# Will this change to a Trainium2 kernel pass its check?

The kernel runs 3 model parts in a row (internlm, longf, tinymoe) on the 8 cores of one Trainium2 chip. It is written with Tile and Bass and kept as a source tree under src/, which a build step joins into one file. The check builds it, runs it in the instruction-level simulator with the race detector on, and compares the outputs with a reference. The source before the change passes.

## The change

~~~diff
--- a/src/longf/handover.py
+++ b/src/longf/handover.py
@@ -20,8 +20,13 @@
         g.wait_ge(getattr(s, f"x2r{l}"), X_IN)
     l, lo = divmod(LOCAL_TOKEN[me], 128)
     g.tensor_copy(t.lown, t.lx[:, l, :, lo : lo + 64]).then_inc(s.xl, 1)
-def out_sp(k, arm):
-    k.nc.sync.wait_ge(*((k.s.pc, 2) if rank(arm) < MATES else (k.s.yb0, 2)))
+def part_out_sp(k):
+    k.nc.sync.wait_ge(k.s.pc, 2)
+def halo_out_sp(k):
+    k.nc.sync.wait_ge(k.s.ld, 1)
+    k.nc.sync.wait_ge(k.s.la, 1)
+def out_sp(k):
+    k.nc.sync.wait_ge(k.s.yb0, 2)
 def sent_sp(k):
     k.nc.sync.wait_ge(k.s.x2s, X_OUT)
     k.nc.sync.wait_ge(k.s.x2hs, HALO)
--- a/src/longf/plan.py
+++ b/src/longf/plan.py
@@ -38,7 +38,7 @@
 def load_rows(k, name, lo=0, hi=6):
     dst, source = {"wo2": (k.t.wo2, "w_o"), "wu": (k.t.wu, "w_up"), "wd": (k.t.wd, "w_down")}[name]
     src = k.ins["longf_" + source].rearrange("(c p) n -> p c n", p=128)
-    if lo == 0:
+    if name not in k.stream.numbers:
         k.stream.book(name, 6)
     for c in range(lo, hi):
         k.stream.start(k.stream.numbers[name][c], dst[:, c], src[:, c], SHORT)
--- a/src/order/experts.py
+++ b/src/order/experts.py
@@ -4,8 +4,7 @@
 from src.tinymoe import down, enter, experts, plan, reduce
 def sp(k):
     k.stream.window = 4
-    plan.load_parts(k, 7, 3, 6)
-    plan.load_pieces(k, 8, 15)
+    plan.load_pieces(k, 9, 15)
 def pe(k):
     enter.spread_pe(k)
     warm.pe(k, 2, 1)
--- a/src/order/longf.py
+++ b/src/order/longf.py
@@ -1,32 +1,20 @@
-from src.common import stream
-from src.common.routes import IDS, rank
+from src.common.routes import IDS
 from src.internlm import gather
 from src.internlm import output as first
-from src.internlm.config import MATES
 from src.longf import attend, handover, plan, scatter
 from src.tinymoe import gates
 from src.tinymoe import plan as mplan
 def sp(k):
     k.stream.window = 2
     small = plan.small(k) + mplan.small(k)
-    for c in range(10):
+    for c in range(12):
         plan.load_rows(k, *(("wo2", c, c + 1) if c < 6 else ("wu", c - 6, c - 5)))
-        for part in small[c : c + 1] if c < 7 else small[2 * c - 7 : 2 * c - 5]:
+        for part in small[c : c + 1] if c < 11 else small[c:]:
             k.stream.start(*part)
-    k.stream.book("piece1", 6)
-    for arm in k.nc.sync.switch_core_id(n=IDS):
-        k.stream.window = 2
-        plan.load_rows(k, "wu", 4, 6)
-        mplan.load_parts(k, 1, 0, 2 if rank(arm) < MATES else 4)
-        handover.out_sp(k, arm)
-        k.stream.window = stream.RING
-        if rank(arm) < MATES:
-            mplan.load_parts(k, 1, 2, 4)
-    mplan.load_parts(k, 1, 4, 6)
-    plan.load_rows(k, "wd")
-    mplan.load_parts(k, 2, 0, 2)
-    k.stream.window = 2
-    mplan.load_parts(k, 2, 2, 3)
+    mplan.run(k, *(
+        [(1, 0, 2), handover.part_out_sp, "full", (1, 2, 6), ("wd", 0, 6), "slow", (2, 0, 1)],
+        [(1, 0, 1), handover.halo_out_sp, "full", (1, 1, 6), handover.out_sp, ("wd", 0, 6), (2, 0, 6), (3, 0, 2), "slow", (3, 2, 4)],
+    ))
 def pe(k):
     fill = [(b, lo, lo + 4) for b in range(4) for lo in (0, 4)]
     steps = {"s": attend.scores_pe, "t": attend.turn_pe, "o": attend.mix_pe}
--- a/src/order/mlp.py
+++ b/src/order/mlp.py
@@ -1,4 +1,4 @@
-from src.common import stream, warm
+from src.common import warm
 from src.common.routes import IDS, rank
 from src.internlm import deliver
 from src.internlm import output as first
@@ -8,17 +8,13 @@
 from src.tinymoe import plan as mplan
 from src.tinymoe.config import SOURCES
 def sp(k):
-    load = mplan.load_parts
-    for pause, full, slow in (
-        (scatter.out_sp, [(2, 3, 6), (3, 0, 3)], [(3, 3, 4)]),
-        (mlp.out_sp, [(3, 4, 6), (4, 0, 6), (5, 0, 6)], [(6, 0, 3)]),
-        (parts.out_sp, [(6, 3, 6)], [(7, 0, 3)]),
-    ):
-        pause(k)
-        for k.stream.window, todo in ((stream.RING, full), (2, slow)):
-            for part in todo:
-                load(k, *part)
-    enter.sent_sp(k, (0, 1, 2))
+    mix, rows, part = scatter.out_sp, mlp.out_sp, parts.out_sp
+    mplan.run(k, *(
+        [mix, "full", (2, 1, 6), (3, 0, 4), "slow", (3, 4, 5), rows, "full", (3, 5, 6), (4, 0, 6), (5, 0, 6), (6, 0, 6), "slow", (7, 0, 2),
+         part, "full", (7, 2, 6), (8, 0, 2), "slow", (8, 2, 3), enter.sent_sp, "full", (8, 3, 6)],
+        [mix, "full", (3, 4, 6), (4, 0, 6), "slow", (5, 0, 1), rows, "full", (5, 1, 6), (6, 0, 6), (7, 0, 5), "slow", (7, 5, 6), (8, 0, 1),
+         part, "full", (8, 1, 6)],
+    ))
 def pe(k):
     output.begin_pe(k)
     first.rest_begin_pe(k, False)
@@ -54,7 +50,7 @@
             enter.spread_scale_pe(k)
         if rank(arm) < MATES:
             deliver.pe(k)
-        warm.pe(k, 14 if rank(arm) < MATES else 6, 5)
+        warm.pe(k, 6, 5)
 def act(k):
     output.act(k)
     k.nc.scalar.preload_act_table_set("gelu_apprx_tanh_and_others")
--- a/src/tinymoe/enter.py
+++ b/src/tinymoe/enter.py
@@ -41,10 +41,8 @@
     k.nc.vector.wait_ge(k.s.hw, 1)
     k.nc.vector.wait_ge(k.s.hp, 2)
     k.nc.vector.tensor_tensor(k.t.hown, k.t.picked, scales(k).unsqueeze(1).to_broadcast([64, CHUNKS, ROWS]), ALU.mult).then_inc(k.s.hw, 1)
-def sent_sp(k, cores):
-    for arm in k.nc.sync.switch_core_id(n=IDS):
-        if rank(arm) in cores:
-            k.nc.sync.wait_ge(k.s.hw, 2)
+def sent_sp(k):
+    k.nc.sync.wait_ge(k.s.hw, 2)
 def send(k, arm):
     g, t, s, me = k.nc.gpsimd, k.t, k.s, rank(arm)
     if me < SOURCES:
--- a/src/tinymoe/plan.py
+++ b/src/tinymoe/plan.py
@@ -1,9 +1,11 @@
 from src.common.arena import LAST, R1, R2, R4, SLOTS
-from src.common.stream import SHORT
+from src.common.routes import IDS, rank
+from src.common.stream import RING, SHORT
 from src.common.types import BF, F32
-from src.internlm.config import MIX_OUT, PART_OUT, TILES, UNITS
+from src.internlm.config import MATES, MIX_OUT, PART_OUT, TILES, UNITS
 from src.internlm.norm import there
 from src.longf.config import X_OUT
+from src.longf.plan import load_rows
 from src.tinymoe.config import CHUNKS, PIECES
 PLACES = {
     "h": (R1 + 41600, (128, 3, 12, 32), BF), "y2": (R2 + 28288, (96, 1536), BF), "part": (R2 + 3712, (128, 12, 96), BF),
@@ -48,4 +50,22 @@
 def load_pieces(k, lo, hi):
     for j in range(lo, hi):
         load_parts(k, j, 0, CHUNKS)
+def run(k, *halves):
+    for j in dict.fromkeys(j for half in halves for j, *_ in (step for step in half if isinstance(step, tuple))):
+        if isinstance(j, int) and f"piece{j}" not in k.stream.numbers:
+            k.stream.book(f"piece{j}", len(parts_of(k, j)))
+        elif not isinstance(j, int) and j not in k.stream.numbers:
+            k.stream.book(j, 6)
+    window = k.stream.window
+    for arm in k.nc.sync.switch_core_id(n=IDS):
+        k.stream.window = window
+        for step in halves[rank(arm) // MATES]:
+            if step == "full":
+                k.stream.window = RING
+            elif step == "slow":
+                k.stream.window = 2
+            elif isinstance(step, tuple):
+                (load_parts if isinstance(step[0], int) else load_rows)(k, *step)
+            else:
+                step(k)
 
~~~

## Review

The change regroups weight loads on the sync queue, some of them earlier, and splits them per half of the cores. Which waits does load_parts in src/tinymoe/plan.py already make?

~~~text
$ cat -n src/tinymoe/plan.py | sed -n '1,50p'
1	from src.common.arena import LAST, R1, R2, R4, SLOTS
2	from src.common.stream import SHORT
3	from src.common.types import BF, F32
4	from src.internlm.config import MIX_OUT, PART_OUT, TILES, UNITS
5	from src.internlm.norm import there
6	from src.longf.config import X_OUT
7	from src.tinymoe.config import CHUNKS, PIECES
8	PLACES = {
9	    "h": (R1 + 41600, (128, 3, 12, 32), BF), "y2": (R2 + 28288, (96, 1536), BF), "part": (R2 + 3712, (128, 12, 96), BF),
10	    "sg": (R2 + 19072, (128, 2, 4, 96), F32), "hid3": (R2 + 12928, (128, 2, 4, 96), BF),
11	    "got": (R4, (128, 8, 96), BF), "goth": (R4 + 1536, (64, 8, 96), BF), "gm": (R4 + 6400, (128, 12), BF), "gt": (R4 + 6432, (96, 5), BF),
12	    "gtf": (R4 + 6464, (96, 5), F32), "gb": (R4 + 6496, (128, 5, 96), F32), "xn": (R4 + 8416, (128, 384), BF), "hown": (R4 + 9184, (64, 12, 32), BF), "hx": (R2 + 32128, (64, 3, 12, 32), BF),
13	    "tb": (R4 + 9952, (96, 192), BF), "onesf": (LAST, (64, 64), F32), "pickr": (LAST + 256, (64, 32), F32), "picked": (LAST + 384, (64, 12, 32), BF), "diag": (R2 + 19072, (96, 5, 96), BF),
14	    **{f"piece{j}": (SLOTS[j % len(SLOTS)], (128, 4, 1536) if kind == "down" else (128, 12, 512), BF) for j, (kind, _) in enumerate(PIECES)},
15	}
16	LOCAL = "gp gq rq xs hp hw hr hs mg mu sl sb hd dw yy pd pa sm su".split()
17	REMOTE = [*(f"x5r{r}" for r in range(3)), "x6r0", "x6r1", "x7r"]
18	SENT = ["x5s", "x6s", "x7s"]
19	EARLY = 9
20	def room(k, j):
21	    s = k.s
22	    if j >= len(SLOTS):
23	        return [(s.mg, 1), (s.mu, 1), (s.mg, 2)][j - len(SLOTS) : j - len(SLOTS) + 1]
24	    zone_a = [(s.tx, 2 * TILES), (s.sq, there(TILES - 1)), (s.acc, TILES)]
25	    units = [(s.pv, UNITS)]
26	    sends = [(s.nt, 2), (s.x1s, MIX_OUT), (s.x1ps, PART_OUT), (s.x2s, X_OUT)]
27	    return [[(s.tx, 6), (s.sq, 9)], [], zone_a, zone_a, units, units, [(s.lo, 1)], [(s.oo, 3)], [(s.oo, 3)], [(s.up, 3)], [(s.dn, 2), (s.yp, 2)], sends][j]
28	def small(k):
29	    parts = [(k.t.gt, k.ins["tinymoe_gates"][:]), (k.t.gm, k.ins["tinymoe_g_m"].rearrange("(p c) -> p c", c=CHUNKS))]
30	    return [(*k.stream.book(name, 1), *part) for name, part in zip(("gates", "gm"), parts)]
31	def parts_of(k, j):
32	    kind, e = PIECES[j]
33	    dst, src = getattr(k.t, f"piece{j}"), k.ins["tinymoe_w_" + kind][e]
34	    if kind == "down":
35	        src, step = src.rearrange("(f p) n -> p f n", p=128), 1
36	    else:
37	        src, step = src.rearrange("(p c) n -> p c n", c=CHUNKS), 2 if j < EARLY else 4
38	    return [(dst[:, c : c + step], src[:, c : c + step]) for c in range(0, dst.shape[1], step)]
39	def load_parts(k, j, lo, hi):
40	    name, parts = f"piece{j}", parts_of(k, j)
41	    if lo == 0:
42	        for sem, value in room(k, j):
43	            k.nc.sync.wait_ge(sem, value)
44	        if name not in k.stream.numbers:
45	            k.stream.book(name, len(parts))
46	    for n, part in list(zip(k.stream.numbers[name], parts))[lo:hi]:
47	        k.stream.start(n, *part, SHORT if j < EARLY else None)
48	def load_pieces(k, lo, hi):
49	    for j in range(lo, hi):
50	        load_parts(k, j, 0, CHUNKS)
~~~

src/tinymoe/plan.py holds the load machinery beside src/common/stream.py, which it imports. How does the stream number its transfers, what does its window limit, and does book depend on the order of starts?

~~~text
$ cat -n src/common/stream.py | sed -n '1,31p'
1	from math import prod
2	RING, SHORT, BIG = 16, 1024, 2**15
3	class Stream:
4	    def __init__(self, nc, tc):
5	        self.nc, self.ring = nc, [tc.alloc_semaphore(f"ring{n}") for n in range(RING)]
6	        self.numbers, self.next, self.window, self.big = {}, 0, RING, set()
7	    def book(self, name, count):
8	        assert name not in self.numbers, name
9	        self.numbers[name] = range(self.next, self.next + count)
10	        self.next += count
11	        return self.numbers[name]
12	    def start(self, n, dst, src, cut=None):
13	        if n >= RING:
14	            self.there(self.nc.sync, n - RING)
15	        if prod(dst.shape) >= BIG:
16	            earlier = sorted(m for m in self.big if m < n)
17	            if self.window < RING and len(earlier) >= self.window:
18	                self.there(self.nc.sync, earlier[-self.window])
19	            self.big.add(n)
20	        self.nc.sync.dma_start(dst, src, max_dma_last_dim=cut).then_inc(self.ring[n % RING], 16)
21	    def load(self, name, *parts, cut=None):
22	        for n, (dst, src) in zip(self.book(name, len(parts)), parts):
23	            self.start(n, dst, src, cut)
24	    def wait(self, engine, *names):
25	        for name in names:
26	            for part in range(len(self.numbers[name])):
27	                self.wait_part(engine, name, part)
28	    def wait_part(self, engine, name, part):
29	        self.there(engine, self.numbers[name][part])
30	    def there(self, engine, n):
31	        engine.wait_ge(self.ring[n % RING], 16 * (n // RING + 1))
~~~

Numbers follow booking, start(n) waits for n-16, and room waits fire where lo is 0. Hazards named: ring order per half, early pieces over live tiles, room waits before an out_sp, and hw reaching 2 on every rank of the first half. What adds to hw in enter.py?

~~~text
$ cat -n src/tinymoe/enter.py | sed -n '1,68p'
1	from src.common import root
2	from src.common.consts import REP
3	from src.common.exchange import send_all
4	from src.common.routes import IDS, NEAR, order, rank
5	from src.common.types import ACT, ALU
6	from src.tinymoe.config import CHUNKS, HALF, ROWS, ROWS_IN, SOURCES
7	def squares_act(k):
8	    k.nc.scalar.wait_ge(k.s.yb, 1)
9	    k.nc.scalar.activation(k.t.xn, k.t.y1b, ACT.Square, accum_out=k.t.ln[:, 4:5]).then_inc(k.s.rq, 1)
10	def pair_pe(k):
11	    k.nc.tensor.wait_ge(k.s.rq, 1)
12	    k.nc.tensor.wait_ge(k.s.yb, 1)
13	    k.nc.tensor.matmul(k.bank[4][:, 388:389], k.t.pair, k.t.ln[:, 4:5], start=True, stop=True).then_inc(k.s.rq, 1)
14	def rms_act(k):
15	    t, rq = k.t, k.s.rq
16	    k.nc.scalar.wait_ge(rq, 2)
17	    root.act(k, rq, 2, k.bank[4][:, 388:389], t.ln[:, 5:6], t.ln[:, 6:7], 1.0 / HALF, t.eps6)
18	def pick_pe(k):
19	    pe, t = k.nc.tensor, k.t
20	    pe.wait_ge(k.s.dd, 2)
21	    pe.wait_ge(k.s.yb, 1)
22	    columns = t.y1b.rearrange("r (q c) -> r c q", c=CHUNKS)
23	    for c in range(CHUNKS):
24	        for h in range(2):
25	            out = k.bank[7][32 * h : 32 * h + 32, ROWS * c : ROWS * c + ROWS]
26	            last = pe.matmul(out, columns[:, c], t.pick[:, ROWS * h : ROWS * h + ROWS], start=True, stop=True, skip_group_check=True)
27	    last.then_inc(k.s.hp, 1)
28	def scale_dve(k):
29	    k.nc.vector.wait_ge(k.s.rq, 4)
30	    k.nc.vector.tensor_scalar(k.t.pickr, k.t.pick[0:64, 0:ROWS], k.t.ln[0:64, 6:7], None, ALU.mult).then_inc(k.s.xs, 1)
31	def scales(k):
32	    return k.bank[4][0:64, 392 : 392 + ROWS]
33	def spread_scale_pe(k):
34	    k.nc.tensor.wait_ge(k.s.xs, 1)
35	    k.nc.tensor.matmul(scales(k), k.t.onesf, k.t.pickr, start=True, stop=True).then_inc(k.s.hp, 1)
36	    k.nc.tensor.wait_ge(k.s.hw, 2)
37	def picked_dve(k):
38	    k.nc.vector.wait_ge(k.s.hp, 1)
39	    k.nc.vector.tensor_copy(k.t.picked.rearrange("p c t -> p (c t)"), k.bank[7][0:64, 0 : ROWS * CHUNKS]).then_inc(k.s.hw, 1)
40	def scaled_dve(k):
41	    k.nc.vector.wait_ge(k.s.hw, 1)
42	    k.nc.vector.wait_ge(k.s.hp, 2)
43	    k.nc.vector.tensor_tensor(k.t.hown, k.t.picked, scales(k).unsqueeze(1).to_broadcast([64, CHUNKS, ROWS]), ALU.mult).then_inc(k.s.hw, 1)
44	def sent_sp(k, cores):
45	    for arm in k.nc.sync.switch_core_id(n=IDS):
46	        if rank(arm) in cores:
47	            k.nc.sync.wait_ge(k.s.hw, 2)
48	def send(k, arm):
49	    g, t, s, me = k.nc.gpsimd, k.t, k.s, rank(arm)
50	    if me < SOURCES:
51	        g.wait_ge(s.hw, 2)
52	        send_all(g, arm, {peer: [(t.hx[:, me], t.hown, 0)] for peer in order(me)}, getattr(s, f"x5r{me}"), s.x5s, NEAR)
53	def spread_pe(k):
54	    pe, t, s = k.nc.tensor, k.t, k.s
55	    pe.wait_ge(s.con, REP)
56	    pe.wait_ge(s.ge, 3)
57	    pe.wait_ge(s.yb, 1)
58	    pe.wait_ge(s.dd, 2)
59	    for r in range(SOURCES):
60	        pe.wait_ge(getattr(s, f"x5r{r}"), ROWS_IN)
61	        pe.matmul(k.bank[5 + r][:, 0 : ROWS * CHUNKS], t.rep[0:64, :], t.hx[:, r], start=True, stop=True).then_inc(s.hr, 1)
62	def gain_dve(k):
63	    dve, t = k.nc.vector, k.t
64	    k.stream.wait(dve, "gm")
65	    for r in range(SOURCES):
66	        dve.wait_ge(k.s.hr, r + 1)
67	        rows = k.bank[5 + r][:, 0 : ROWS * CHUNKS].rearrange("p (c t) -> p c t", c=CHUNKS)
68	        dve.tensor_tensor(t.h[:, r], rows, t.gm.unsqueeze(2).to_broadcast([128, CHUNKS, ROWS]), ALU.mult).then_inc(k.s.hs, 1)
~~~

Which order do the engines follow in the mlp stage, and where do the three out_sp waits and the hw steps stand for each half?

~~~text
$ cat -n src/order/mlp.py | sed -n '1,80p'
1	from src.common import stream, warm
2	from src.common.routes import IDS, rank
3	from src.internlm import deliver
4	from src.internlm import output as first
5	from src.internlm.config import MATES
6	from src.longf import finish, mlp, output, parts, scatter
7	from src.tinymoe import enter, gates
8	from src.tinymoe import plan as mplan
9	from src.tinymoe.config import SOURCES
10	def sp(k):
11	    load = mplan.load_parts
12	    for pause, full, slow in (
13	        (scatter.out_sp, [(2, 3, 6), (3, 0, 3)], [(3, 3, 4)]),
14	        (mlp.out_sp, [(3, 4, 6), (4, 0, 6), (5, 0, 6)], [(6, 0, 3)]),
15	        (parts.out_sp, [(6, 3, 6)], [(7, 0, 3)]),
16	    ):
17	        pause(k)
18	        for k.stream.window, todo in ((stream.RING, full), (2, slow)):
19	            for part in todo:
20	                load(k, *part)
21	    enter.sent_sp(k, (0, 1, 2))
22	def pe(k):
23	    output.begin_pe(k)
24	    first.rest_begin_pe(k, False)
25	    for b in (2, 3):
26	        first.rest_pe(k, False, b, 0, 8)
27	    gates.pe(k)
28	    output.pe(k)
29	    output.pair_pe(k)
30	    first.rest_begin_pe(k, True)
31	    first.rest_pe(k, True, 2, 0, 4)
32	    mlp.turn_pe(k)
33	    first.rest_pe(k, True, 2, 4, 8)
34	    first.rest_pe(k, True, 3, 0, 8)
35	    warm.pe(k, 4, 5)
36	    for arm in k.nc.tensor.switch_core_id(n=IDS):
37	        if rank(arm) >= MATES:
38	            deliver.pe(k, behind=False)
39	    warm.pe(k, 8, 5)
40	    for q in range(3):
41	        mlp.up_pe(k, q)
42	    for tile in range(2):
43	        for q in range(3):
44	            mlp.down_pe(k, tile, q)
45	    for arm in k.nc.tensor.switch_core_id(n=IDS):
46	        parts.begin_pe(k)
47	        warm.pe(k, 3, 5)
48	        parts.add_pe(k)
49	        finish.pe(k)
50	        if rank(arm) < SOURCES:
51	            warm.pe(k, 4, 5)
52	            enter.pick_pe(k)
53	            enter.pair_pe(k)
54	            enter.spread_scale_pe(k)
55	        if rank(arm) < MATES:
56	            deliver.pe(k)
57	        warm.pe(k, 14 if rank(arm) < MATES else 6, 5)
58	def act(k):
59	    output.act(k)
60	    k.nc.scalar.preload_act_table_set("gelu_apprx_tanh_and_others")
61	    for arm in k.nc.scalar.switch_core_id(n=IDS):
62	        if rank(arm) >= MATES:
63	            deliver.act(k)
64	    for q in range(3):
65	        mlp.gelu_act(k, q)
66	    k.nc.scalar.preload_act_table_set("natural_log_exp_and_others")
67	    for tile in range(2):
68	        parts.copy(k, tile, k.nc.scalar)
69	    for arm in k.nc.scalar.switch_core_id(n=IDS):
70	        finish.act(k)
71	        if rank(arm) < SOURCES:
72	            enter.squares_act(k)
73	            enter.rms_act(k)
74	        if rank(arm) < MATES:
75	            deliver.act(k)
76	def dve(k):
77	    first.rest_dve(k, False)
78	    gates.dve(k)
79	    output.dve(k)
80	    mlp.turned_dve(k)
~~~

The changed waits name ld, la, pc, yb0 and hw; room in src/tinymoe/plan.py names pv, lo and oo among others. Which lines of src/ increment or wait on ld, la, pc, yb0, lo, oo, hw and pv?

~~~text
$ grep -rnE 's\.(ld|la|pc|yb0|lo|oo|hw|pv)\b' src
src/tinymoe/plan.py:25:    units = [(s.pv, UNITS)]
src/tinymoe/plan.py:27:    return [[(s.tx, 6), (s.sq, 9)], [], zone_a, zone_a, units, units, [(s.lo, 1)], [(s.oo, 3)], [(s.oo, 3)], [(s.up, 3)], [(s.dn, 2), (s.yp, 2)], sends][j]
src/tinymoe/enter.py:36:    k.nc.tensor.wait_ge(k.s.hw, 2)
src/tinymoe/enter.py:39:    k.nc.vector.tensor_copy(k.t.picked.rearrange("p c t -> p (c t)"), k.bank[7][0:64, 0 : ROWS * CHUNKS]).then_inc(k.s.hw, 1)
src/tinymoe/enter.py:41:    k.nc.vector.wait_ge(k.s.hw, 1)
src/tinymoe/enter.py:43:    k.nc.vector.tensor_tensor(k.t.hown, k.t.picked, scales(k).unsqueeze(1).to_broadcast([64, CHUNKS, ROWS]), ALU.mult).then_inc(k.s.hw, 1)
src/tinymoe/enter.py:47:            k.nc.sync.wait_ge(k.s.hw, 2)
src/tinymoe/enter.py:51:        g.wait_ge(s.hw, 2)
src/internlm/output.py:25:    k.nc.vector.tensor_copy(k.t.pf[:, j, 0:2].rearrange("p b t -> p (b t)"), k.bank[bank][:, 0:256]).then_inc(k.s.pc, 1)
src/internlm/output.py:28:    k.nc.vector.tensor_copy(k.t.yT[:, j, 0:2].rearrange("p b t -> p (b t)"), k.bank[bank][:, 0:256]).then_inc(k.s.yb0, 1)
src/internlm/output.py:33:        for sem, value in ((s.te, UNITS), (s.pc, 2), (s.yb0, 2)):
src/internlm/output.py:39:            last.then_inc(s.oo, 1)
src/internlm/output.py:55:        last.then_inc(k.s.oo, 1)
src/internlm/output.py:58:    dve.wait_ge(k.s.oo, 1)
src/internlm/output.py:63:    dve.wait_ge(k.s.oo, 3 if own else 2)
src/internlm/gather.py:17:    k.nc.gpsimd.wait_ge(k.s.pc, j + 1)
src/common/softmax.py:49:        engine.wait_ge(k.s.pv, u - 1)
src/common/softmax.py:59:    accumulate(pe, mix, ((v, weights[:, 128 * j : 128 * j + 128]) for j, v in enumerate(values))).then_inc(k.s.pv, 1)
src/common/softmax.py:61:    engine.wait_ge(k.s.pv, u + 1)
src/order/attention.py:90:    attend.scores_pe(k, 9, [(s.pc, 1)])
src/order/attention.py:101:    lproject.pe(k, 0, 0, (s.yb0, 2))
src/order/attention.py:116:    output.next_pe(k, 0, 5, [(s.pc, 1)])
src/order/attention.py:124:    lproject.pe(k, 0, 1, (s.yb0, 1))
src/longf/handover.py:7:    g.wait_ge(s.yb0, j + 1)
src/longf/handover.py:13:    g.wait_ge(s.ld, n)
src/longf/handover.py:14:    g.wait_ge(s.la, n)
src/longf/handover.py:24:    k.nc.sync.wait_ge(*((k.s.pc, 2) if rank(arm) < MATES else (k.s.yb0, 2)))
src/longf/output.py:26:    last.then_inc(s.lo, 1)
src/longf/output.py:32:    dve.wait_ge(s.lo, 1)
src/longf/project.py:36:    dve.tensor_scalar(t.q[0:64, 1, here], acc[0:64, 128:256], SCALE, None, ALU.mult).then_inc(k.s.ld, 1)
src/longf/project.py:41:    a.copy(t.vv[:, l], acc[:, 128:320]).then_inc(k.s.la, 1)
src/longf/attend.py:12:        free = [(k.s.ld, 2), (k.s.la, 2), (k.s.con, RANKED)]
~~~

enter.py shows hw rising in picked_dve and scaled_dve at lines 39 and 43, and the PE feeds them at order/mlp.py line 50 under rank below SOURCES. For which ranks does the vector queue run these two steps, and does another rank then wait for hw?

~~~text
$ cat -n src/order/mlp.py | sed -n '76,104p'
76	def dve(k):
77	    first.rest_dve(k, False)
78	    gates.dve(k)
79	    output.dve(k)
80	    mlp.turned_dve(k)
81	    first.rest_dve(k, True)
82	    output.rest_dve(k)
83	    for tile in range(2):
84	        parts.copy(k, tile, k.nc.vector)
85	    for arm in k.nc.vector.switch_core_id(n=IDS):
86	        finish.dve(k)
87	        if rank(arm) < SOURCES:
88	            enter.picked_dve(k)
89	            enter.scale_dve(k)
90	            enter.scaled_dve(k)
91	def pool(k):
92	    mlp.share_pool(k)
93	    for arm in k.nc.gpsimd.switch_core_id(n=IDS):
94	        first_half = rank(arm) < MATES
95	        if not first_half:
96	            first.add_pool(k)
97	            deliver.send_all(k, arm)
98	        for tile in range(2):
99	            parts.send(k, arm, tile)
100	        if first_half:
101	            first.add_pool(k)
102	            enter.send(k, arm)
103	            deliver.send_all(k, arm)
104	PROGRAMS = (sp, pool, pe, act, dve)
~~~

enter.sent_sp loses its core list and would run for the whole first half of ranks. Which values do SOURCES and MATES have in src/?

~~~text
$ grep -rnE '(SOURCES|MATES|UNITS|IDS|TILES|X_OUT|HALO|PIECES|CHUNKS|LOCAL_TILE|RANKED|MIX_OUT|PART_OUT)\b.* = |def (rank|order|there)|^PIECES|return .*NEAR' src
src/tinymoe/config.py:3:CHUNKS = 12
src/tinymoe/config.py:5:SOURCES, ROWS = 3, 32
src/tinymoe/config.py:11:PIECES = [("gate", 0), ("up", 0), ("gate", 1), ("up", 1), ("down", 0), ("gate", 2), ("up", 2), ("down", 1),
src/internlm/norm.py:7:def there(i):
src/internlm/config.py:2:TILES = 5
src/internlm/config.py:3:CHUNKS = 16
src/internlm/config.py:6:UNITS = TILES * GROUP
src/internlm/config.py:8:MATES, OWN = 4, 2
src/internlm/config.py:12:HEAD_CHUNKS = 8
src/internlm/config.py:14:MIX_IN, MIX_OUT = 4 * 4, 5 * 16
src/internlm/config.py:15:PART_IN, PART_OUT = 8, 4 * 8
src/common/stream.py:30:    def there(self, engine, n):
src/common/routes.py:4:IDS = 128
src/common/routes.py:7:def rank(arm):
src/common/routes.py:12:def order(me):
src/common/routes.py:22:    return pid, rid, mask & NEAR if mask == ALL else mask
src/common/consts.py:14:EPS, CAUSAL, PAIR, RANKED, REP = 4, 8, 12, 18, 20
src/longf/config.py:2:CHUNKS = 6
src/longf/config.py:4:MATES = 4
src/longf/config.py:9:UNITS = 6
src/longf/config.py:11:LOCAL_TILE = ({1: 0, 2: 1}, {4: 0, 3: 1})
src/longf/config.py:14:X_IN, X_OUT, HALO = 4 * 4, 2 * 16, 8
src/longf/config.py:15:MIX_IN, MIX_OUT = 4, 4 * 4
src/longf/config.py:17:PART_IN, PART_OUT = 8, 2 * 2 * 8
~~~

The new sync order changes the experts stage too. Which sync steps follow, and which engines consume the pieces there?

~~~text
$ cat -n src/order/experts.py | sed -n '1,38p'
1	from src.common import warm
2	from src.internlm import deliver
3	from src.longf import finish
4	from src.tinymoe import down, enter, experts, plan, reduce
5	def sp(k):
6	    k.stream.window = 4
7	    plan.load_parts(k, 7, 3, 6)
8	    plan.load_pieces(k, 8, 15)
9	def pe(k):
10	    enter.spread_pe(k)
11	    warm.pe(k, 2, 1)
12	    for e in range(5):
13	        experts.pe(k, "gate", e)
14	        experts.pe(k, "up", e)
15	        if e:
16	            down.pe(k, e - 1)
17	    down.pe(k, 4)
18	    warm.pe(k, 7, 3)
19	    reduce.sum_pe(k)
20	def act(k):
21	    k.nc.scalar.preload_act_table_set("silu_and_others")
22	    for e in range(5):
23	        experts.silu_act(k, e)
24	    for n in (1, 3):
25	        reduce.copy(k, n, k.nc.scalar)
26	def dve(k):
27	    enter.gain_dve(k)
28	    for e in range(5):
29	        experts.hidden_dve(k, e)
30	    for n in (0, 2):
31	        reduce.copy(k, n, k.nc.vector)
32	    reduce.sum_dve(k)
33	def pool(k):
34	    finish.pool(k)
35	    reduce.scatter_pool(k)
36	    reduce.finish_pool(k)
37	PROGRAMS = (sp, pool, pe, act, dve)
38	ARRIVAL, LAST = (deliver.arrived_sp,), (deliver.rest_sp, finish.arrived_sp)
~~~

order/mlp.py lines 85 to 90 run picked_dve and scaled_dve under rank below SOURCES, and SOURCES is 3 while MATES is 4, so rank 3 would wait for hw without them. Does anything else in src/ name hw or call these two steps?

~~~text
$ grep -rnE '\bhw\b|picked_dve|scaled_dve|sent_sp|sem_clear|clear' src
src/tinymoe/plan.py:16:LOCAL = "gp gq rq xs hp hw hr hs mg mu sl sb hd dw yy pd pa sm su".split()
src/tinymoe/enter.py:36:    k.nc.tensor.wait_ge(k.s.hw, 2)
src/tinymoe/enter.py:37:def picked_dve(k):
src/tinymoe/enter.py:39:    k.nc.vector.tensor_copy(k.t.picked.rearrange("p c t -> p (c t)"), k.bank[7][0:64, 0 : ROWS * CHUNKS]).then_inc(k.s.hw, 1)
src/tinymoe/enter.py:40:def scaled_dve(k):
src/tinymoe/enter.py:41:    k.nc.vector.wait_ge(k.s.hw, 1)
src/tinymoe/enter.py:43:    k.nc.vector.tensor_tensor(k.t.hown, k.t.picked, scales(k).unsqueeze(1).to_broadcast([64, CHUNKS, ROWS]), ALU.mult).then_inc(k.s.hw, 1)
src/tinymoe/enter.py:44:def sent_sp(k, cores):
src/tinymoe/enter.py:47:            k.nc.sync.wait_ge(k.s.hw, 2)
src/tinymoe/enter.py:51:        g.wait_ge(s.hw, 2)
src/main.py:19:    k.t.used.clear()
src/order/mlp.py:21:    enter.sent_sp(k, (0, 1, 2))
src/order/mlp.py:88:            enter.picked_dve(k)
src/order/mlp.py:90:            enter.scaled_dve(k)
src/longf/handover.py:25:def sent_sp(k):
~~~

Pieces 7 and 8 wait for oo of 3 and now start before the later sync waits. What precedes the third oo step in src/internlm/output.py, and which tiles does the matmul read?

~~~text
$ cat -n src/internlm/output.py | sed -n '16,72p'
16	        last = accumulate(pe, out, chunks(k, slot, b), new=b == 0 and not own, done=not own)
17	    if not own:
18	        last.then_inc(s.pp, 1)
19	def add_pe(k, j, bank):
20	    k.nc.tensor.wait_ge(getattr(k.s, f"x1p{j}"), PART_IN)
21	    part = k.t.pr[:, j, 0:2].rearrange("p b t -> p (b t)")
22	    k.nc.tensor.matmul(k.bank[bank][:, 0:256], k.t.ident, part, start=False, stop=True, skip_group_check=True).then_inc(k.s.ob, 1)
23	def part_dve(k, j, bank):
24	    k.nc.vector.wait_ge(k.s.pp, j + 1)
25	    k.nc.vector.tensor_copy(k.t.pf[:, j, 0:2].rearrange("p b t -> p (b t)"), k.bank[bank][:, 0:256]).then_inc(k.s.pc, 1)
26	def next_dve(k, j, bank):
27	    k.nc.vector.wait_ge(k.s.ob, j + 1)
28	    k.nc.vector.tensor_copy(k.t.yT[:, j, 0:2].rearrange("p b t -> p (b t)"), k.bank[bank][:, 0:256]).then_inc(k.s.yb0, 1)
29	def first_pe(k, b, lo, hi):
30	    pe, t, s, y = k.nc.tensor, k.t, k.s, k.bank[1].rearrange("p (b t) -> p b t", b=BLOCKS)
31	    if b == lo == 0:
32	        pe.wait_ge(getattr(s, f"x1t{TILE0}"), MIX_IN)
33	        for sem, value in ((s.te, UNITS), (s.pc, 2), (s.yb0, 2)):
34	            pe.wait_ge(sem, value)
35	    accumulate(pe, y[:, b], chunks(k, TILE0, b)[lo:hi], new=b == lo == 0, done=False)
36	    if hi == HEAD_CHUNKS:
37	        last = pe.matmul(y[:, b, 0:FIRST], block(t.xo0, b), t.ident[0:FIRST, 0:FIRST], start=False, stop=b == BLOCKS - 1, skip_group_check=True)
38	        if b == BLOCKS - 1:
39	            last.then_inc(s.oo, 1)
40	def rest_block(k, b):
41	    return k.bank[1][:, 256 * (b - 2) : 256 * (b - 1)]
42	def rest_begin_pe(k, own):
43	    pe, t, s = k.nc.tensor, k.t, k.s
44	    pe.wait_ge(s.ys, 2 if own else 1)
45	    for b in (2, 3) if own else ():
46	        for j in range(OWN):
47	            out = rest_block(k, b)[:, 128 * j : 128 * j + 128]
48	            pe.matmul(out, block(t.xo[:, j], b), t.ident, start=b == 2 and j == 0, stop=False, skip_group_check=True)
49	def rest_pe(k, own, b, first, end):
50	    t, tiles = k.t, slice(0, OWN) if own else slice(OWN, 2 * OWN)
51	    pairs = ((block(t.wo[:, c], b), t.mixT[:, tiles, c // 2, c % 2]) for c in range(first, end))
52	    new = not own and b == 2 and first == 0
53	    last = accumulate(k.nc.tensor, rest_block(k, b), pairs, new=new, done=end == HEAD_CHUNKS)
54	    if b == BLOCKS - 1 and end == HEAD_CHUNKS:
55	        last.then_inc(k.s.oo, 1)
56	def first_dve(k):
57	    dve, t, y = k.nc.vector, k.t, k.bank[1].rearrange("p (b t) -> p b t", b=BLOCKS)
58	    dve.wait_ge(k.s.oo, 1)
59	    dve.tensor_copy(t.pf0, y[:, :, FIRST:128])
60	    dve.tensor_copy(t.own0, y[:, :, 0:FIRST]).then_inc(k.s.ys, 1)
61	def rest_dve(k, own):
62	    dve, t, rest = k.nc.vector, k.t, k.bank[1].rearrange("p (b j t) -> p j b t", b=2, j=OWN)
63	    dve.wait_ge(k.s.oo, 3 if own else 2)
64	    dve.tensor_copy(t.own if own else t.pf[:, :, 2:4], rest).then_inc(k.s.ys, 1)
65	def add_pool(k):
66	    g, t, s = k.nc.gpsimd, k.t, k.s
67	    g.wait_ge(s.x1p2, PART_IN)
68	    g.wait_ge(s.ys, 1)
69	    g.tensor_tensor(t.yT0, t.own0, t.pr0, ALU.add).then_inc(s.yp, 1)
70	    g.wait_ge(s.x1p3, PART_IN)
71	    g.wait_ge(s.ys, 3)
72	    g.tensor_tensor(t.yT[:, :, 2:4], t.own, t.pr[:, :, 2:4], ALU.add).then_inc(s.yp, 1)
~~~

The second half now waits for ld and la of 1 on the sync queue. Where do the longf projections raise these two?

~~~text
$ cat -n src/longf/project.py | sed -n '1,41p'
1	from src.common.matmul import accumulate
2	from src.common.types import ACT, ALU
3	from src.longf.config import B_3, B_K, B_Q, B_V, CHUNKS, SCALE, X_IN
4	KBANK, QBANK = (5, 2), (6, 3)
5	def join_pool(k):
6	    g, t = k.nc.gpsimd, k.t
7	    k.stream.wait(g, "heads_w_q", "heads_w_k")
8	    for n, w in enumerate((t.wq2, t.wk2)):
9	        g.tensor_copy(t.w3[:, :, 64 * n : 64 * n + 64], w[:, :, 128:192]).then_inc(k.s.wj, 1)
10	def pe(k, n, l, free):
11	    pe, t, s = k.nc.tensor, k.t, k.s
12	    if n == 0:
13	        k.stream.wait(pe, "heads_w_k", "heads_w_q", "heads_w_v", "biases")
14	        pe.wait_ge(s.wj, 2)
15	    pe.wait_ge(*free)
16	    ones, row = t.ones[64:65, :], lambda at, lo, hi: t.rows[64:65, at + lo : at + hi]
17	    kacc, qacc = k.bank[KBANK[n]], k.bank[QBANK[n]]
18	    biases = [(kacc[:, 0:128], row(B_K, 0, 128), ones), (kacc[:, 128:256], row(B_3, 0, 128), ones), (qacc[:, 0:128], row(B_Q, 0, 128), ones), (qacc[:, 128:320], ones, row(B_V, 0, 192))]
19	    for j, (out, left, right) in enumerate(biases):
20	        pe.matmul(out, left, right, start=j % 2 == 0, stop=False, skip_group_check=True)
21	    x = [t.lx[:, l, c] for c in range(CHUNKS)]
22	    pe.wait_ge(getattr(s, f"x2r{l}"), X_IN)
23	    for c in range(CHUNKS):
24	        ends = c == CHUNKS - 1
25	        pe.matmul(kacc[:, 0:128], t.wk2[:, c, 0:128], x[c], start=False, stop=ends, skip_group_check=True)
26	        last = pe.matmul(kacc[:, 128:256], t.w3[:, c], x[c], start=False, stop=ends, skip_group_check=True)
27	    last.then_inc(s.lk, 1)
28	    accumulate(pe, qacc[:, 0:128], ((t.wq2[:, c, 0:128], x[c]) for c in range(CHUNKS)), new=False)
29	    accumulate(pe, qacc[:, 128:320], ((x[c], t.wv2[:, c]) for c in range(CHUNKS)), new=False).then_inc(s.lq, 1)
30	def dve(k, n, l):
31	    dve, t, acc = k.nc.vector, k.t, k.bank[KBANK[n]]
32	    here = slice(128 * l, 128 * l + 128)
33	    dve.wait_ge(k.s.lk, n + 1)
34	    dve.tensor_copy(t.kk[:, 0, here], acc[:, 0:128])
35	    dve.tensor_copy(t.kk[0:64, 1, here], acc[64:128, 128:256])
36	    dve.tensor_scalar(t.q[0:64, 1, here], acc[0:64, 128:256], SCALE, None, ALU.mult).then_inc(k.s.ld, 1)
37	def act(k, n, l):
38	    a, t, acc = k.nc.scalar, k.t, k.bank[QBANK[n]]
39	    a.wait_ge(k.s.lq, n + 1)
40	    a.activation(t.q[:, 0, 128 * l : 128 * l + 128], acc[:, 0:128], ACT.Copy, scale=SCALE)
41	    a.copy(t.vv[:, l], acc[:, 128:320]).then_inc(k.s.la, 1)
~~~

Projection order decides whether ld and la can rise before later loads. In which order do the PE arms of src/order/attention.py run lproject for tiles 0 and 1 behind pc and yb0, from line 81 on?

~~~text
$ cat -n src/order/attention.py | sed -n '81,160p'
81	    output.next_pe(k, 0, 5, [(s.ex, 5)])
82	    attend.turn_pe(k, 6)
83	    output.next_pe(k, 1, 6, [(s.ex, 6)])
84	    attend.turn_pe(k, 7)
85	    heads.pe(k, 4)
86	    attend.mix_pe(k, 6)
87	    attend.mix_pe(k, 7)
88	    output.next_pe(k, 2, 3, [(s.ve, 4), (s.rp, 4)])
89	    attend.scores_pe(k, 8)
90	    attend.scores_pe(k, 9, [(s.pc, 1)])
91	    output.add_pe(k, 0, 5)
92	    output.add_pe(k, 1, 6)
93	    k.nc.tensor.wait_ge(s.ex, 9)
94	    warm.pe(k, 3, 0)
95	    attend.turn_pe(k, 8)
96	    warm.pe(k, 1, 0)
97	    attend.turn_pe(k, 9)
98	    warm.pe(k, 2, 0)
99	    attend.mix_pe(k, 8)
100	    attend.mix_pe(k, 9)
101	    lproject.pe(k, 0, 0, (s.yb0, 2))
102	    lproject.pe(k, 1, 1, (s.ex, 10))
103	    for u in (10, 11, 12):
104	        lattend.scores_pe(k, u)
105	    output.next_pe(k, 3, 1, [(s.te, 10)])
106	def second_pe(k):
107	    s = k.s
108	    k.stream.wait(k.nc.tensor, "xo", "wo")
109	    output.next_pe(k, 2, 5, [(s.ex, 5)])
110	    attend.turn_pe(k, 6)
111	    output.next_pe(k, 3, 6, [(s.ex, 6)])
112	    attend.turn_pe(k, 7)
113	    heads.pe(k, 4)
114	    attend.mix_pe(k, 6)
115	    attend.mix_pe(k, 7)
116	    output.next_pe(k, 0, 5, [(s.pc, 1)])
117	    attend.scores_pe(k, 8)
118	    attend.scores_pe(k, 9)
119	    output.add_pe(k, 0, 5)
120	    attend.turn_pe(k, 8)
121	    attend.turn_pe(k, 9)
122	    attend.mix_pe(k, 8)
123	    attend.mix_pe(k, 9)
124	    lproject.pe(k, 0, 1, (s.yb0, 1))
125	    output.next_pe(k, 1, 1, [(s.te, 10)])
126	    output.add_pe(k, 1, 1)
127	    lproject.pe(k, 1, 0, (s.ex, 10))
128	    for u in (10, 11, 12):
129	        lattend.scores_pe(k, u)
130	def act(k):
131	    k.nc.scalar.preload_act_table_set("natural_log_exp_and_others")
132	    for i in range(3):
133	        norm.act(k, i)
134	    project.value_act(k, 0)
135	    norm.act(k, 3)
136	    heads.act(k, 0)
137	    project.value_act(k, 1)
138	    norm.half_act(k, 0)
139	    heads.act(k, 1)
140	    norm.half_act(k, 1)
141	    attend.exp_act(k, 0)
142	    attend.exp_act(k, 1)
143	    norm.last_act(k)
144	    attend.turned_act(k, 0)
145	    project.value_act(k, 2)
146	    attend.turned_act(k, 1)
147	    heads.act(k, 2)
148	    attend.exp_act(k, 2)
149	    attend.exp_act(k, 3)
150	    attend.turned_act(k, 2)
151	    project.value_act(k, 3)
152	    attend.turned_act(k, 3)
153	    heads.act(k, 3)
154	    attend.exp_act(k, 4)
155	    attend.exp_act(k, 5)
156	    attend.turned_act(k, 4)
157	    attend.turned_act(k, 5)
158	    attend.exp_act(k, 6)
159	    attend.exp_act(k, 7)
160	    project.value_act(k, 4)
~~~

The lines read show oo rising before the parts steps, and ld and la raised by the longf projections. Rank 3 gets the hw wait without an hw step. Does the check stop on rank 3?

## Verdict

1. The change splits the sync loads by half, with some loads earlier and waits moved. enter.sent_sp loses its list (0, 1, 2) and is now a step of the first half, chosen by rank(arm) // MATES.
2. Ring order: stream.py lines 13-19 wait for n-16 and for smaller numbers. Both halves start booked pieces in ascending order, each part once, so no wait points forward.
3. Memory: pieces 2 and 3 keep zone_a (plan.py line 24). Pieces 4 and 5 keep pv of UNITS. Piece 6 keeps lo. Pieces 7 and 8 keep oo of 3, behind the last reads of wo and mixT (output.py line 55).
4. Blocking: order/mlp.py lines 30-34 raise oo before the parts steps. halo_out_sp waits for ld and la, raised per projection (project.py lines 36, 41), and attention.py lines 101 and 124 project on both halves.
5. Heaviest risk: hw. Its increments are enter.py lines 39 and 43, called at order/mlp.py lines 88 and 90 under rank below SOURCES. SOURCES is 3 and MATES is 4, so rank 3 (worker 4) waits for hw of 2 with no increment. The old list left it out.
6. Sync on rank 3 stops before piece 8 parts 3 to 5 and pieces 9 to 14; the expert matmuls likely wait for them for ever. It comes out as a deadlock.

Forecast: deadlock.

## The check

~~~text
tile_stack_internlm_longf_tinymoe.py: 44 modules, 1878 lines
E   concourse.bass_interp.DeadlockException: Deadlock detected!
Core 2 deadlocked waiting for Sem235 (y2d), sem=0 is_ge 1 in I-83790:  SP DMACopy no_sync_deps=[I-83789] wait:S[y2d]>=1 out=[dt.bfloat16@out_2_set:R[SP_tmp_84111][[1536, 96], [1, 1536]], R64[SP_bcreg1_lo:SP_bcreg1_hi]] in=[dt.bfloat16@timed_kernel/y2_174_set:[[1536, 96], [1, 1536]], R64[SP_bcreg1_lo:SP_bcreg1_hi]] queue=qSPDynamicHW mode=Copy oob_is_err=False cce_op=AluOpType.bypass single_packet=False ant_dge_precooked=True  update:S[DMAHW3_88]+=16 layer=timed_kernel
Core 2 deadlocked waiting for Sem215 (sm), sem=0 is_ge 1 in I-83327: DVE TensorCopy wait:S[sm]>=1 out=[dt.bfloat16@timed_kernel/tb_187_set:[[192, 96], [1, 192]]] in=[dt.float32@banks_set+2560:[[4096, 96], [1, 192]]]  update:S[su]++1 layer=timed_kernel
Core 2 deadlocked waiting for Sem97 (barrier_Pool_Activation_PE_DVE_SP_release), sem=0 is_ge 1 in I-84125: ACT EventSemaphore wait:S[barrier_Pool_Activation_PE_DVE_SP_release]>=1  update:S[barrier_Pool_Activation_PE_DVE_SP_release]--1 layer=timed_kernel
Core 2 deadlocked waiting for Sem216 (su), sem=0 is_ge 1 in I-81620:  PL RemoteDMAHostgenTriggerAnt wait:S[su]>=1 out=[dt.bfloat16@timed_kernel/y2_174_set+49536:[[1536, 4], [1, 128]], dt.bfloat16@timed_kernel/y2_174_set+74112:[[1536, 4], [1, 128]], dt.bfloat16@timed_kernel/y2_174_set+512:[[1536, 4], [1, 64]], dt.bfloat16@timed_kernel/y2_174_set+49664:[[1536, 4], [1, 64]], dt.bfloat16@timed_kernel/y2_174_set+384:[[1536, 4], [1, 128]], dt.bfloat16@timed_kernel/y2_174_set+24960
Core 2 deadlocked waiting for Sem143 (x6r0), sem=12 is_ge 16 in I-83252:  PE Matmult wait:S[x6r0]>=16 out=[dt.float32@banks_set+2688:[[4096, 96], [1, 64]]] in=[dt.bfloat16@timed_kernel/ident_94_set:[[128, 64], [1, 64]], dt.bfloat16@timed_kernel/goth_179_set:[[768, 64], [1, 96]]] start_tensor_calc=True stop_tensor_calc=False tile_size=(64, 128) tile_position=(0, 0)  layer=timed_kernel
(cores stuck: [0, 1, 2, 3, 4, 5, 6, 7]; every core's waits and its program are in check.log)
1 failed
~~~

## Finding the cause

The run ended in a deadlock: core 2 holds x6r0 at 12 where 16 is asked, so a peer's rows likely did not arrive, and the shown lines print no wait of core 3. For which semaphores does core 3 wait?

~~~text
$ grep -rnE 'Core 3 deadlocked|\(hw\)|(SP|PE) .*wait:S\[(hw|ring)' check.log
30: I-232:  SP DMACopy wait:S[ring0]>=16 out=[dt.bfloat16@timed_kernel/xo0_123_set:[[512, 64], [1, 192]]] in=[dt.bfloat16@internlm_x_set+131456:[[2048, 64], [1, 192]]] queue=qSPDynamicHW mode=Copy oob_is_err=True cce_op=AluOpType.bypass single_packet=False ant_dge_precooked=False  update:S[ring0]+=16 layer=timed_kernel
31: I-234:  SP DMACopy wait:S[ring1]>=16 out=[dt.bfloat16@timed_kernel/xo0_123_set+192:[[512, 64], [1, 320]]] in=[dt.bfloat16@internlm_x_set+132480:[[2048, 64], [1, 320]]] queue=qSPDynamicHW mode=Copy oob_is_err=True cce_op=AluOpType.bypass single_packet=False ant_dge_precooked=False  update:S[ring1]+=16 layer=timed_ke
32: I-236:  SP DMACopy wait:S[ring2]>=16 out=[dt.bfloat16@timed_kernel/wo_133_set:[[4096, 128], [512, 4], [1, 192]]] in=[dt.bfloat16@internlm_w_o_set+2097536:[[2048, 128], [262144, 4], [1, 192]]] queue=qSPDynamicHW mode=Copy oob_is_err=True cce_op=AluOpType.bypass single_packet=False ant_dge_precooked=True  update:S[ri
33: I-238:  SP DMACopy wait:S[ring3]>=16 out=[dt.bfloat16@timed_kernel/wo_133_set+2048:[[4096, 128], [512, 4], [1, 192]]] in=[dt.bfloat16@internlm_w_o_set+3146112:[[2048, 128], [262144, 4], [1, 192]]] queue=qSPDynamicHW mode=Copy oob_is_err=True cce_op=AluOpType.bypass single_packet=False ant_dge_precooked=True  update
34: I-240:  SP DMACopy wait:S[ring4]>=16 out=[dt.bfloat16@timed_kernel/wo_133_set+192:[[4096, 128], [512, 4], [1, 320]]] in=[dt.bfloat16@internlm_w_o_set+2098560:[[2048, 128], [262144, 4], [1, 320]]] queue=qSPDynamicHW mode=Copy oob_is_err=True cce_op=AluOpType.bypass single_packet=False ant_dge_precooked=True  update:
35: I-242:  SP DMACopy wait:S[ring5]>=16 out=[dt.bfloat16@timed_kernel/wo_133_set+2240:[[4096, 128], [512, 4], [1, 320]]] in=[dt.bfloat16@internlm_w_o_set+3147136:[[2048, 128], [262144, 4], [1, 320]]] queue=qSPDynamicHW mode=Copy oob_is_err=True cce_op=AluOpType.bypass single_packet=False ant_dge_precooked=True  update
40: I-247:  SP DMACopy wait:S[ring0]>=16 out=[dt.bfloat16@timed_kernel/xo0_123_set:[[512, 64], [1, 192]]] in=[dt.bfloat16@internlm_x_set+131648:[[2048, 64], [1, 192]]] queue=qSPDynamicHW mode=Copy oob_is_err=True cce_op=AluOpType.bypass single_packet=False ant_dge_precooked=False  update:S[ring0]+=16 layer=timed_kernel
41: I-249:  SP DMACopy wait:S[ring1]>=16 out=[dt.bfloat16@timed_kernel/xo0_123_set+192:[[512, 64], [1, 320]]] in=[dt.bfloat16@internlm_x_set+132800:[[2048, 64], [1, 320]]] queue=qSPDynamicHW mode=Copy oob_is_err=True cce_op=AluOpType.bypass single_packet=False ant_dge_precooked=False  update:S[ring1]+=16 layer=timed_ke
42: I-251:  SP DMACopy wait:S[ring2]>=16 out=[dt.bfloat16@timed_kernel/wo_133_set:[[4096, 128], [512, 4], [1, 192]]] in=[dt.bfloat16@internlm_w_o_set+2097728:[[2048, 128], [262144, 4], [1, 192]]] queue=qSPDynamicHW mode=Copy oob_is_err=True cce_op=AluOpType.bypass single_packet=False ant_dge_precooked=True  update:S[ri
[cut]
~~~

The check's output lists all 8 cores as stuck but the shown lines print the waits of core 2 alone. In the changed source, which lines now call sent_sp and put the hw wait on the sync queue?

~~~text
$ grep -rnE 'sent_sp|halves\[|SOURCES|import .*rank' src
src/tinymoe/experts.py:2:from src.tinymoe.config import BLOCKS, CHUNKS, PIECES, SOURCES, TOKENS
src/tinymoe/experts.py:9:        pe.wait_ge(s.hs, SOURCES)
src/tinymoe/reduce.py:3:from src.common.routes import CORES, EIGHT, IDS, NEAR, rank
src/tinymoe/config.py:5:SOURCES, ROWS = 3, 32
src/tinymoe/plan.py:2:from src.common.routes import IDS, rank
src/tinymoe/plan.py:62:        for step in halves[rank(arm) // MATES]:
src/tinymoe/enter.py:4:from src.common.routes import IDS, NEAR, order, rank
src/tinymoe/enter.py:6:from src.tinymoe.config import CHUNKS, HALF, ROWS, ROWS_IN, SOURCES
src/tinymoe/enter.py:44:def sent_sp(k):
src/tinymoe/enter.py:48:    if me < SOURCES:
src/tinymoe/enter.py:57:    for r in range(SOURCES):
src/tinymoe/enter.py:63:    for r in range(SOURCES):
src/internlm/plan.py:2:from src.common.routes import IDS, rank
src/internlm/deliver.py:2:from src.common.routes import CORES, EIGHT, IDS, rank, to_any
src/internlm/gather.py:2:from src.common.routes import order, rank
src/common/consts.py:4:from src.common.routes import IDS, rank
src/common/exchange.py:2:from src.common.routes import ALL, near, rank, route, shares
src/order/mlp.py:2:from src.common.routes import IDS, rank
src/order/mlp.py:9:from src.tinymoe.config import SOURCES
src/order/mlp.py:14:         part, "full", (7, 2, 6), (8, 0, 2), "slow", (8, 2, 3), enter.sent_sp, "full", (8, 3, 6)],
src/order/mlp.py:46:        if rank(arm) < SOURCES:
src/order/mlp.py:67:        if rank(arm) < SOURCES:
src/order/mlp.py:83:        if rank(arm) < SOURCES:
src/order/attention.py:2:from src.common.routes import IDS, rank
src/longf/parts.py:3:from src.common.routes import order, rank
src/longf/handover.py:2:from src.common.routes import order, rank
src/longf/handover.py:30:def sent_sp(k):
src/longf/mlp.py:3:from src.common.routes import IDS, order, rank
src/longf/finish.py:3:from src.common.routes import CORES, EIGHT, IDS, rank, to_any
src/longf/scatter.py:2:from src.common.routes import order, rank
~~~

order/mlp.py line 14 puts enter.sent_sp in the first-half list and plan.py line 62 gives it to ranks 0 to 3. Which core has the waits on hw or on ring semaphores?

~~~text
$ grep -rnE 'deadlocked waiting for Sem[0-9]+ \((hw|ring[0-9]+|xs|hp)\)' check.log
10899: Core 3 deadlocked waiting for Sem203 (hw), sem=0 is_ge 2 in instruction I-55235
10903: Core 3 deadlocked waiting for Sem102 (ring1), sem=112 is_ge 128 in instruction I-82896
~~~

Which semaphores does core 3 wait for in check.log?

~~~text
$ grep -rnE '^Core 3 deadlocked|^ *Core 3 ' check.log
10899: Core 3 deadlocked waiting for Sem203 (hw), sem=0 is_ge 2 in instruction I-55235
10900: Core 3 deadlocked waiting for Sem213 (pd), sem=0 is_ge 1 in instruction I-80080
10901: Core 3 deadlocked waiting for Sem206 (mg), sem=3 is_ge 4 in instruction I-83279
10902: Core 3 deadlocked waiting for Sem208 (sl), sem=3 is_ge 4 in instruction I-83311
10903: Core 3 deadlocked waiting for Sem102 (ring1), sem=112 is_ge 128 in instruction I-82896
~~~

check.log lines 10899 and 10903 show core 3 with hw at 0 where 2 is asked and ring1 at 112 where 128 is asked. Does the kernel pass once rank 3 skips the hw wait and ranks 0 to 2 keep it?

On core 3 (rank 3) an instruction waits for hw of 2 while hw is 0 (check.log line 10899). The new list in src/order/mlp.py line 14 runs enter.sent_sp, and src/tinymoe/plan.py line 62 gives that list to ranks 0 to 3. The hw steps picked_dve and scaled_dve run only below SOURCES = 3 (order/mlp.py line 83), so nothing raises hw on rank 3. Its sync queue stops before piece 8 from part 3 on, and a later consumer waits for ring1 of 128 at 112 (line 10903). Core 2 shows x6r0 at 12 where 16 is asked, likely a contribution missing from core 3; the check lists all 8 cores as stuck. The change dropped the core list (0, 1, 2) from sent_sp.

~~~diff
--- a/src/tinymoe/enter.py
+++ b/src/tinymoe/enter.py
@@ -42,7 +42,8 @@
     k.nc.vector.wait_ge(k.s.hp, 2)
     k.nc.vector.tensor_tensor(k.t.hown, k.t.picked, scales(k).unsqueeze(1).to_broadcast([64, CHUNKS, ROWS]), ALU.mult).then_inc(k.s.hw, 1)
 def sent_sp(k):
-    k.nc.sync.wait_ge(k.s.hw, 2)
+    if rank(k.arm) < SOURCES:
+        k.nc.sync.wait_ge(k.s.hw, 2)
 def send(k, arm):
     g, t, s, me = k.nc.gpsimd, k.t, k.s, rank(arm)
     if me < SOURCES:
--- a/src/tinymoe/plan.py
+++ b/src/tinymoe/plan.py
@@ -58,7 +58,7 @@
             k.stream.book(j, 6)
     window = k.stream.window
     for arm in k.nc.sync.switch_core_id(n=IDS):
-        k.stream.window = window
+        k.stream.window, k.arm = window, arm
         for step in halves[rank(arm) // MATES]:
             if step == "full":
                 k.stream.window = RING
~~~

The kernel likely passes. Rank 3 goes straight from piece 8 part 2 to part 3, ranks 0 to 2 keep the wait for hw of 2, and the order of the loads per half stays as the change set it.

~~~text
tile_stack_internlm_longf_tinymoe.py: 44 modules, 1879 lines
Relative error of output 0 in the simulator: 3.482e-03
Relative error of output 1 in the simulator: 5.736e-03
Relative error of output 2 in the simulator: 6.972e-03
1 passed
~~~

The fix was run again with one part left out at a time (lines of the changed kernel):
- src/tinymoe/enter.py:45: needed; without it: E   concourse.bass_interp.DeadlockException: Deadlock detected!
- src/tinymoe/plan.py:61: needed; without it: E   AttributeError: 'types.SimpleNamespace' object has no attribute 'arm'

## Why

The change made enter.sent_sp wait for hw of 2 without its core list (0, 1, 2) and placed it in the first-half list in src/order/mlp.py, which src/tinymoe/plan.py gives to ranks 0 to 3. The two steps that raise hw, picked_dve and scaled_dve, run only for ranks below SOURCES, which is 3. check.log shows core 3 with hw at 0 where 2 was asked. With the wait limited to ranks below SOURCES the kernel passed; without that condition, at src/tinymoe/enter.py line 45, it deadlocked again. How the other cores came to hang, such as core 2 on x6r0, was not isolated. In these runs the sync wait for hw held on the ranks that run the hw steps and failed when rank 3, which runs neither, was included.

Read before the verdict: src/tinymoe/plan.py:1-50, src/common/stream.py:1-31, src/tinymoe/enter.py:1-68, src/order/mlp.py:1-80, src/order/mlp.py:76-104, src/order/experts.py:1-38, src/internlm/output.py:16-72, src/longf/project.py:1-41, src/order/attention.py:81-160.
